# Will this change to a Trainium2 kernel pass its check?

The kernel runs 3 model parts in a row (qwen306, citri, f5) on the 8 cores of one Trainium2 chip. It is written with Tile and Bass and kept as a source tree under src/, which a build step joins into one file. The check builds it, runs it in the instruction-level simulator with the race detector on, and compares the outputs with a reference. The source before the change passes.

## The change

~~~diff
--- a/src/citri/mix.py
+++ b/src/citri/mix.py
@@ -78,7 +78,6 @@
             cond = f5.silu_cond(k, s)
         else:
             k.late.project(s, "up", 1, 2)
-            rows = late.rows(k, s, 0, 64, 1)
         sq, h = [], []
         gain = c.span(f"g_a{b}").unsqueeze(2)
         for g, cen in enumerate(joined(k, s) if b else centred(k, s)):
@@ -86,8 +85,8 @@
             sq.append(s.act(nc.scalar.activation(part("sq", g), part("cen", g), ACT.Square)))
             s.dve.need(cen)
             h.append(s.dve(nc.vector.tensor_tensor(out=part("h", g), in0=part("cen", g), in1=gain[:, 3 * g : 3 * g + 3].to_broadcast([128, 3, n]), op=ALU.mult)))
-        if b:
-            rows()
+        if b == 0:
+            late.rows(k, s, 0, 64, 5)()
         up = []
         items = [k.stream.use(s, f"cup{b}{g}") for g in range(3)]
         def project(g, tiles, k0=0, k1=CT):
@@ -184,6 +183,7 @@
                 k.late.silu(s, 2, 7)
         s.ends_at(m, ar.psum[0], ar.psum[2], *([t["yb"]] if b else []))
         if b:
+            s.sp.need(y[-1])
             residual(k, s)
         else:
             s.ends_at(kept, ar.psum[3])
--- a/src/citri/plan.py
+++ b/src/citri/plan.py
@@ -38,7 +38,7 @@
     "y1T": (21824, [P, 6, 88], BF16),
 }
 IN_RING = {"y1all": (114688, [P, 8, 768], BF16)}
-PLACES = {"cup10": WORK + 36864, "cup11": WORK + 43008, "cup12": 40960, "cdown10": 47104, "cse1": 57344, "cdown11": 114688, "cdown12": 120832}
+PLACES = {"cup10": WORK + 36864, "cup11": WORK + 43008, "cup12": 57344, "cdown10": 114688, "cdown11": 120832, "cdown12": 6144, "cse1": 12288}
 def loads(ins):
     def cut(k):
         return lambda t: t[:, 0:3072].rearrange("p (k n) -> p k n", k=k)
@@ -54,5 +54,5 @@
             (lambda t: t[0:96, 576:1344], ins[f"citri_w_ex{b}"][:, :]),
         ]
     up0, up1, up2, down0, down1, down2, se = block(1)
-    return list(block(0)), [up1, up0, up2, down0, se, down1, down2]
+    return list(block(0)), [up1, up0, up2, down0, down1, down2, se]
 
--- a/src/f5/plan.py
+++ b/src/f5/plan.py
@@ -50,8 +50,8 @@
     **{f"y2all{i}": (36864 + 4096 * i, [64, 8, WIDE], BF16) for i in range(PARTS)},
 }
 PLACES = {
-    "fqkv": 0, "fup1": 6144, "fup0": 14336, "fwo0": 57344, "fwo1": 65536,
-    "fup2": 73728, "fup3": 81920, "fdown0": 40960, "fdown1": 90112, "fdown2": 98304, "fdown3": 106496,
+    "fqkv": 0, "fup0": 15360, "fup1": 23552, "fwo0": 31744, "fwo1": 57344, "fup2": 65536, "fup3": 73728,
+    "fdown0": 81920, "fdown1": 90112, "fdown2": 98304, "fdown3": 106496,
 }
 def loads(ins):
     def cut(k, a=0, b=None):
@@ -63,5 +63,5 @@
     wo = [(f"fwo{j}", 4096, [(cut(4), rows(ins["f5_w_o"][512 * j : 512 * (j + 1), :]))]) for j in range(2)]
     up = [(f"fup{j}", 4096, [(cut(8), rows(ins["f5_w_up"][:, 512 * j : 512 * (j + 1)]))]) for j in range(4)]
     down = [(f"fdown{j}", 4096, [(cut(4), rows(ins["f5_w_down"][512 * j : 512 * (j + 1), :]))]) for j in range(4)]
-    return mod, [qkv, *up[:2], *wo, *up[2:], *down]
+    return mod, [qkv, up[0], *wo, *up[1:], *down]
 
--- a/src/qwen306/plan.py
+++ b/src/qwen306/plan.py
@@ -52,7 +52,7 @@
     "rb": (30720, [P, 128], F32),
     "y0T": (31232, [P, 8, 128], BF16),
 }
-IN_RING = {f"y0all{i}": (at, [P, 8, c1 - c0], BF16) for i, (at, (c0, c1)) in enumerate(zip((22528, 28672, 34816), PIECES))}
+IN_RING = {f"y0all{i}": (at, [P, 8, c1 - c0], BF16) for i, (at, (c0, c1)) in enumerate(zip((40960, 47104, 53248), PIECES))}
 FIRST = [f"w{w}" for w, _, _ in QKV] + [f"wo{j}" for j in range(4)]
 def loads(ins):
     def cut(k):
--- a/src/schedule.py
+++ b/src/schedule.py
@@ -42,7 +42,7 @@
     vectors(k)
     with exchange(k, q["mixRB"][:], q["mixRA"][:], sems=2) as x:
         Woven(k).run()
-        k.stream.fill("cup01")
+        k.stream.fill("cup02")
         own_x(k)
         for sem, half in enumerate("BA"):
             x.all_to_all([tuple(q[f"mix{side}{half}"][:].rearrange("p r h t -> p r (h t)") for side in "RS")], "R p S f -> S p R f", sem=sem)
@@ -52,23 +52,25 @@
     with exchange(k, q["partR0"][:], q["partR1"][:], k.t["eA"][:], sems=3) as x:
         qmlp.partner_pass(k, x)
         qmlp.finish(k)
-        k.stream.fill("cdown10")
+        k.stream.fill("cup10")
         halo.gather(k, x, 2)
 def citri(k):
     t, f = k.t, k.f
     mod = (f["mod"][:].rearrange("p (r f) -> p r f", r=8), f["modS"][:], "R p f -> S p R f")
-    with exchange(k, t["parts"][:], mod[0], sems=2) as x:
+    y0 = qwen_output.rows(k, 0, 64)
+    with exchange(k, t["parts"][:], mod[0], *(out[:, 1:] for out, _ in y0), sems=3) as x:
         block(k, 0)
-        k.stream.fill("cse1")
+        k.stream.fill("cup12")
         sums(k, x)
         x.all_gather(mod, sem=1)
-    gate(k, 0, "fup1")
+        x.to_zero(y0, sem=2)
+    gate(k, 0, "fqkv")
     entry = [(f["hA"][:].rearrange("p r k t -> p r (k t)"), f["hS"][:].rearrange("p k t -> p (k t)"), "R p f -> S p R f"), (f["rsA"][:], f["rsS"][:], "R p f -> S p R f")]
-    y0 = qwen_output.rows(k, 0, 64)
-    with exchange(k, t["parts"][:], *(out for out, _, _ in entry), *(out[:, 1:] for out, _ in y0), sems=4) as x:
+    with exchange(k, t["parts"][:], *(out for out, _, _ in entry), sems=3) as x:
         block(k, 1)
+        k.stream.fill("fup0")
+        qwen_output.store(k, "A")
         sums(k, x)
-        x.to_zero(y0, sem=3)
         gate(k, 1, None, lambda s: setup.prepare(k, s), lambda s, i, ready: setup.mean(k, s, i, ready))
         f5_attention.centre(k)
         x.gather_each(entry[0], sem=1)
@@ -87,11 +89,9 @@
     outs = [out[:, 1:] for out, _ in (*parts, *rows)]
     with exchange(k, *outs, stream="out", sems=PARTS + 1) as x:
         x.enter_zero(*outs)
-        x.to_zero(rows, sem=PARTS, entered=True)
         f5_mlp.mlp(k)
-        qwen_output.store(k, "A")
+        x.to_zero(rows, *([part] for part in parts), entered=True)
         citri_output.store(k)
         qwen_output.store(k, "B")
-        x.to_zero(*([part] for part in parts), entered=True)
     f5_output.store(k)
 
~~~

## Review

The diff moves late.rows in src/citri/mix.py from the block 1 branch to block 0 and changes its last argument from 1 to 5. Which tiles, engines and waits stand around the moved call, and what follows it in block 0?

~~~text
$ cat -n src/citri/mix.py | sed -n '55,125p'
55	        s.dve.need(done)
56	        cen = s.dve(nc.vector.tensor_tensor(out=t["cen"][:, 3 * g : 3 * g + 3, 0:n], in0=three(ar.bank(g), n), in1=t["mean"][:, 0:n].unsqueeze(1).to_broadcast([128, 3, n]), op=ALU.add))
57	        yield cen
58	    s.ends_at(done, t["dg0"], c.cols16)
59	    s.ends_at(cen, ar.psum[0], t["mean"])
60	def joined(k, s):
61	    nc, t, n = k.nc, k.t, COLS[1]
62	    for g in range(2):
63	        bank = three(k.arena.bank(AHEAD[g]), n)
64	        for i in range(3 * g, 3 * g + 3):
65	            m = s.dve(nc.vector.scalar_tensor_tensor(out=t["cen"][:, i, 0:n], in0=bank[:, i % 3, :], scalar=t["g1"][:, i : i + 1], in1=t[f"cx{g}"][:, i % 3, :], op0=ALU.mult, op1=ALU.add))
66	        cen = t["cen"][:, 3 * g : 3 * g + 3, 0:n]
67	        s.dve.need(m)
68	        m = s.dve(nc.vector.scalar_tensor_tensor(out=cen, in0=k.arena.bank(0)[:, 0:n].unsqueeze(1).to_broadcast([128, 3, n]), scalar=-BACK, in1=cen, op0=ALU.mult, op1=ALU.add))
69	        yield m
70	    s.ends_at(m, t["cx0"], t["cx1"], k.arena.psum[0])
71	def block(k, b):
72	    nc, t, c, ar = k.nc, k.t, k.consts, k.arena
73	    n = COLS[b]
74	    part = lambda name, g: t[name][:, 3 * g : 3 * g + 3, 0:n]
75	    with Section(k, f"citri_mix{b}") as s:
76	        if b == 0:
77	            layer_scale(k, s)
78	            cond = f5.silu_cond(k, s)
79	        else:
80	            k.late.project(s, "up", 1, 2)
81	            rows = late.rows(k, s, 0, 64, 1)
82	        sq, h = [], []
83	        gain = c.span(f"g_a{b}").unsqueeze(2)
84	        for g, cen in enumerate(joined(k, s) if b else centred(k, s)):
85	            s.act.need(cen)
86	            sq.append(s.act(nc.scalar.activation(part("sq", g), part("cen", g), ACT.Square)))
87	            s.dve.need(cen)
88	            h.append(s.dve(nc.vector.tensor_tensor(out=part("h", g), in0=part("cen", g), in1=gain[:, 3 * g : 3 * g + 3].to_broadcast([128, 3, n]), op=ALU.mult)))
89	        if b:
90	            rows()
91	        up = []
92	        items = [k.stream.use(s, f"cup{b}{g}") for g in range(3)]
93	        def project(g, tiles, k0=0, k1=CT):
94	            s.pe.need(items[g][1])
95	            for i in tiles:
96	                pairs = [(cols(blocks(items[g][0].t, CT)[:, kk, :], i), t["h"][:, kk, 0 : n + 1]) for kk in range(k0, k1)]
97	                m = chain(s, cols(ar.bank(4 + g), i, n + 1), pairs, [h[kk // 3] for kk in range(k0, k1)], first=not k0, more=k1 < CT)
98	            return m
99	        for k0 in (0, 3):
100	            for g in range(3):
101	                project(g, (0,), k0, k0 + 3)
102	        rest = rstd_diagonal(k, s, [t["sq"][:, i, :] for i in range(CT)], [sq[i // 3] for i in range(CT)], n, BACK, EPS, 3, t["rs"], t["diag"])
103	        next(rest)
104	        for g in range(2):
105	            up.append(s.pe(project(g, range(1, 4))))
106	        def bias(g):
107	            s.dve.need(up[g])
108	            added = ar.bank(4 + g)[:, 0 : 4 * n + 4].rearrange("p (k n) -> p k n", k=4)[:, :, n]
109	            return s.dve(nc.vector.tensor_tensor(out=t["bias"][:, 4 * g : 4 * g + 4], in0=added, in1=c.span(f"b_up{b}")[:, 4 * g : 4 * g + 4], op=ALU.add))
110	        biased = [bias(0)]
111	        rstd, m = spread(k, s, t["diag"], n, 3, next(rest))
112	        s.dve.need(m)
113	        spreaded = s.dve(nc.vector.tensor_copy(t["rstd"][:, 0:n], rstd))
114	        s.ends_at(spreaded, ar.psum[1])
115	        up.append(s.pe(project(2, range(1, 4))))
116	        for j in range(3):
117	            k.stream.free(s, f"cup{b}{j}", up[j])
118	        if b:
119	            k.late.project(s, "gate", 2, 7)
120	        else:
121	            s.pe.need(spreaded)
122	            ahead = [conv(k, s, 1, AHEAD[g], lambda i: t["xc0"][:, i, 2:], g) for g in range(2)]
123	            s.ends_at(ahead[1], t["dg1"], t["xc0"])
124	            mod = f5.modulate(k, s, ar.bank(AHEAD[1])[:, 384:390], cond)
125	        gelu, summed = [], []
~~~

Block 0 now runs the rows call with argument 5 at line 89 of the changed mix.py, just ahead of project on banks 4 to 6. From late.rows in the diff: where is it defined, and who else names rows, late or qwen_output?

~~~text
$ grep -rnE 'def rows|late\.rows|qwen_output\.|k\.late|import.*late|def store|def to_zero|y0all|def fill|def ends_at' src
src/citri/mix.py:8:from src.qwen306 import late
src/citri/mix.py:44:    k.late.project(s, "gate", 1, 4)
src/citri/mix.py:45:    k.late.silu(s, 1, 4)
src/citri/mix.py:80:            k.late.project(s, "up", 1, 2)
src/citri/mix.py:81:            rows = late.rows(k, s, 0, 64, 1)
src/citri/mix.py:119:            k.late.project(s, "gate", 2, 7)
src/citri/mix.py:183:                k.late.product(s, 1, 2)
src/citri/mix.py:184:                k.late.silu(s, 2, 7)
src/citri/output.py:15:def rows(k):
src/citri/output.py:18:def store(k):
src/citri/plan.py:45:    def rows(w):
src/schedule.py:15:from src.qwen306 import late
src/schedule.py:31:    k.late = late.Late(k)
src/schedule.py:67:    y0 = qwen_output.rows(k, 0, 64)
src/schedule.py:86:    parts, rows = [(f[f"y2all{i}"][:], f[f"y2all{i}"][:, 0]) for i in range(PARTS)], qwen_output.rows(k, 64, 128)
src/schedule.py:92:        qwen_output.store(k, "A")
src/schedule.py:94:        qwen_output.store(k, "B")
src/qwen306/output.py:3:def rows(k, lo, hi):
src/qwen306/output.py:4:    return [(y[lo:hi], y[lo:hi, 0]) for y in (k.q[f"y0all{i}"] for i in range(len(PIECES)))]
src/qwen306/output.py:5:def store(k, half):
src/qwen306/output.py:9:            y = k.q[f"y0all{i}"]
src/qwen306/mlp.py:101:    nc, q, ar, late = k.nc, k.q, k.arena, k.late
src/qwen306/plan.py:55:IN_RING = {f"y0all{i}": (at, [P, 8, c1 - c0], BF16) for i, (at, (c0, c1)) in enumerate(zip((22528, 28672, 34816), PIECES))}
src/qwen306/plan.py:60:    def rows(w):
src/qwen306/late.py:62:def rows(k, s, lo, hi, bank, ready=None):
src/qwen306/late.py:71:            m = s.act(nc.scalar.copy(q[f"y0all{i}"][lo:hi, 0], wide[lo:hi, c0:c1]))
src/qwen306/late.py:72:            s.ends_at(m, q[f"y0all{i}"])
src/common/stream.py:26:    def fill(self, last):
src/common/order.py:35:    def ends_at(self, mark, *tensors):
src/common/exchange.py:42:    def to_zero(self, *moves, sem=0, after=None, entered=False):
src/f5/output.py:3:def store(k):
src/f5/plan.py:59:    def rows(w):
src/f5/attention.py:17:        k.late.project(s, "up", 2, 4)
src/f5/attention.py:21:        k.late.product(s, 2, 4)
src/f5/attention.py:34:            k.late.down(s, half, bank)
src/f5/attention.py:35:            k.late.take(s, half, bank)
~~~

The grep put rows at src/qwen306/late.py line 62, with the y0all copy on the scalar engine at line 71. Which PSUM banks, source tiles and readiness marks does rows use?

~~~text
$ cat -n src/qwen306/late.py | sed -n '1,80p'
1	from concourse import mybir
2	from src.common.mm import blocks, chain, cols, turn_blocks
3	from src.common.order import Section
4	from src.qwen306.config import EARLY, HT, KT, LATE, PIECES
5	ALU, ACT = mybir.AluOpType, mybir.ActivationFunctionType
6	N = 2 * LATE
7	class Late:
8	    def __init__(self, k):
9	        self.k, self.marks = k, {}
10	    def mark(self, s, key, mark):
11	        self.marks[key] = s, mark
12	        return mark
13	    def need(self, s, lane, *keys):
14	        lane.need(*(m for of, m in map(self.marks.get, keys) if of is s))
15	    def four(self, bank):
16	        return self.k.arena.bank(bank)[:, 0 : 4 * N]
17	    def sil(self, g):
18	        return self.k.q[f"silL{g % 2}"]
19	    def project(self, s, name, g, bank):
20	        k, h = self.k, self.k.q["h2L"]
21	        item, loaded = k.stream.use(s, f"{name}{g}")
22	        s.pe.need(loaded)
23	        for i in range(4):
24	            m = chain(s, cols(k.arena.bank(bank), i, N), [(cols(blocks(item.t, KT)[:, kk, :], i), h[:, :, kk, :]) for kk in range(KT)])
25	        m = self.mark(s, (name, g), s.pe(m))
26	        k.stream.free(s, f"{name}{g}", m)
27	        s.ends_at(m, h)
28	        return m
29	    def silu(self, s, g, bank):
30	        nc, sil = self.k.nc, self.sil(g)
31	        self.need(s, s.act, ("gate", g))
32	        m = s.act(nc.scalar.activation(sil[:], self.four(bank), ACT.Tanh, scale=0.5))
33	        s.dve.need(m)
34	        m = self.mark(s, ("silu", g), s.dve(nc.vector.scalar_tensor_tensor(out=sil[:], in0=sil[:], scalar=1.0, in1=self.four(bank), op0=ALU.add, op1=ALU.mult)))
35	        s.ends_at(m, sil, self.k.arena.psum[bank // 2])
36	        return m
37	    def product(self, s, g, bank):
38	        hid = self.k.q["hidL"]
39	        self.need(s, s.dve, ("up", g), ("silu", g))
40	        m = s.dve(self.k.nc.vector.scalar_tensor_tensor(out=hid[:, 4 * g : 4 * g + 4, :].rearrange("p k n -> p (k n)"), in0=self.sil(g)[:], scalar=0.5, in1=self.four(bank), op0=ALU.mult, op1=ALU.mult))
41	        s.ends_at(m, hid, self.sil(g), self.k.arena.psum[bank // 2])
42	        return m
43	    def down(self, s, half, bank):
44	        k, hid = self.k, self.k.q["hidL"]
45	        items = [k.stream.use(s, f"down{j}")[0].t for j in range(HT // 4)]
46	        for i in range(4):
47	            pairs = [(cols(blocks(items[kk // 4], 4)[:, kk % 4, :], 4 * half + i), hid[:, kk, :]) for kk in range(HT)]
48	            m = chain(s, cols(k.arena.bank(bank), i, N), pairs)
49	        m = self.mark(s, ("down", half), s.pe(m))
50	        for j in range(HT // 4):
51	            k.stream.free(s, f"down{j}", m)
52	        s.ends_at(m, hid)
53	    def take(self, s, half, bank):
54	        nc, q, four = self.k.nc, self.k.q, slice(4 * half, 4 * half + 4)
55	        acc = self.four(bank).rearrange("p (k n) -> p k n", k=4)
56	        self.need(s, s.act, ("down", half))
57	        m = s.act(nc.scalar.copy(q["partSL"][:, four, :], acc[:, :, LATE:N]))
58	        s.ends_at(m, q["partSL"])
59	        s.dve.need(m)
60	        m = s.dve(nc.vector.tensor_tensor(out=q["xL"][:, four, :], in0=acc[:, :, 0:LATE], in1=q["xL"][:, four, :], op=ALU.add))
61	        s.ends_at(m, q["xL"], self.k.arena.psum[bank // 2])
62	def rows(k, s, lo, hi, bank, ready=None):
63	    nc, q = k.nc, k.q
64	    s.pe.need(ready)
65	    wide = k.arena.bank16(bank)
66	    done = s.pe(turn_blocks(s, wide, [q["y0T"][:, kk, 0:hi] for kk in range(KT)]))
67	    s.ends_at(done, q["y0T"], k.consts.ident)
68	    def take():
69	        s.act.need(done)
70	        for i, (c0, c1) in enumerate(PIECES):
71	            m = s.act(nc.scalar.copy(q[f"y0all{i}"][lo:hi, 0], wide[lo:hi, c0:c1]))
72	            s.ends_at(m, q[f"y0all{i}"])
73	        s.ends_at(m, k.arena.psum[bank // 2])
74	    return take
75	def finish(k):
76	    nc, q = k.nc, k.q
77	    with Section(k, "qwen_late") as s:
78	        m = s.dve(nc.vector.tensor_tensor(out=q["y0T"][:, :, EARLY:128], in0=q["xL"][:], in1=q["partRL"][:], op=ALU.add))
79	        s.ends_at(m, q["xL"], q["partRL"])
80	        rows(k, s, 64, 128, 6, m)()
~~~

late.py lines 65 to 73 show PE writing bank16(5), then ACT copying it out, with psum[2] ended at the last copy; mix.py line 97 then writes bank 5 again with waits on items and h. Hazards so far: bank 5 overwrite, y0all memory, stream fill order, exchange counts. From ends_at in order.py: does Section order accesses inside itself, or only the listed needs?

~~~text
$ cat -n src/common/order.py | sed -n '1,80p'
1	from typing import NamedTuple
2	class Mark(NamedTuple):
3	    lane: object
4	    n: int
5	class Lane:
6	    def __init__(self, engine, sem):
7	        self.engine, self.sem, self.n, self.seen = engine, sem, 0, {}
8	    def __call__(self, inst):
9	        inst.then_inc(self.sem, 1)
10	        self.n += 1
11	        return Mark(self, self.n)
12	    def need(self, *marks):
13	        for m in marks:
14	            if m is not None and self.seen.get(m.lane, 0) < m.n:
15	                self.engine.wait_ge(m.lane.sem, m.n)
16	                self.seen[m.lane] = m.n
17	class Section:
18	    def __init__(self, kit, name):
19	        self.kit, self.name, nc = kit, name, kit.nc
20	        self.pe = Lane(nc.tensor, kit.sems["pe"])
21	        self.act = Lane(nc.scalar, kit.sems["act"])
22	        self.dve = Lane(nc.vector, kit.sems["dve"])
23	        self.pool = Lane(nc.gpsimd, kit.sems["pool"])
24	        self.sp = Lane(nc.sync, kit.sems["sp"])
25	        self.dmas, self.ends, self.done = {}, {}, {}
26	    def __enter__(self):
27	        self.guard = self.kit.tc.tile_critical(name=self.name, done=self.done)
28	        self.guard.__enter__()
29	        return self
30	    def dma(self, sem, out, in_, engine=None):
31	        lane = self.dmas.setdefault(id(sem), Lane(None, sem))
32	        (engine or self.kit.nc.sync).dma_start(out=out, in_=in_).then_inc(sem, 16)
33	        lane.n += 16
34	        return Mark(lane, lane.n)
35	    def ends_at(self, mark, *tensors):
36	        for t in tensors:
37	            self.ends[id(t)] = (t, mark)
38	    def __exit__(self, *exc):
39	        if exc[0] is None:
40	            for t, mark in self.ends.values():
41	                self.done.setdefault((mark.lane.sem, mark.n), []).append(t[:])
42	            for lane in (self.pe, self.act, self.dve, self.pool, self.sp, *self.dmas.values()):
43	                if lane.n:
44	                    self.done.setdefault((lane.sem, lane.n), [])
45	        return self.guard.__exit__(*exc)
~~~

order.py lines 12 to 16 and 35 to 44 show that the waits order.py itself places come from need, while ends_at stores tensor and mark in ends, from which __exit__ fills done. So bank 5 hangs on PE's waits. From chain, turn_blocks and cols in late.py and COLS, AHEAD, PIECES: where are they defined, and with which values?

~~~text
$ grep -rnE '^def (chain|turn_blocks|cols|blocks|turn)\b|^(COLS|AHEAD|PIECES|CT|KT|EARLY|LATE|WORK)\b.*=|def bank|bank16|COLS, |COLS =|PIECES =|y0T"?\]' src
src/citri/mix.py:5:from src.citri.config import A_AT, AHEAD, B_AT, C, COLS, CT, EPS, HT, TAPS
src/citri/config.py:5:COLS = (92, 88)
src/citri/config.py:10:AHEAD = (3, 7)
src/citri/output.py:8:    turned = s.pe(turn_blocks(s, ar.bank16(6), [t["y1T"][:, i, :] for i in range(CT)]))
src/citri/output.py:12:        m = s.act(nc.scalar.copy(t["y1all"][0:88, 0], ar.bank16(6)[0:88, 0:768]))
src/citri/gate.py:6:from src.citri.config import AHEAD, COLS, CT, POSITIONS, WARM
src/citri/halo.py:22:    nc.vector.tensor_copy(xc[:, :, 4:68], q["y0T"][:, 0:6, 0:64])
src/citri/halo.py:23:    nc.vector.tensor_copy(xc[:, :, 76:92], q["y0T"][:, 0:6, 64:80])
src/citri/halo.py:33:    s.ends_at(m, xc, q["y0T"], t["eA"])
src/qwen306/config.py:3:KT = D // 128
src/qwen306/config.py:10:EARLY, LATE = 80, 48
src/qwen306/config.py:13:PIECES = (0, 384), (384, 768), (768, 1024)
src/qwen306/mlp.py:118:            y.append(s.dve(nc.vector.tensor_tensor(out=q["y0T"][:, c0:c1, 0:EARLY], in0=acc, in1=q["x2T"][:, c0:c1, 0:EARLY], op=ALU.add)))
src/qwen306/mlp.py:127:        s.ends_at(y[-1], q["x2T"], q["y0T"])
src/qwen306/attention.py:6:EARLY = 3
src/qwen306/late.py:65:    wide = k.arena.bank16(bank)
src/qwen306/late.py:66:    done = s.pe(turn_blocks(s, wide, [q["y0T"][:, kk, 0:hi] for kk in range(KT)]))
src/qwen306/late.py:67:    s.ends_at(done, q["y0T"], k.consts.ident)
src/qwen306/late.py:78:        m = s.dve(nc.vector.tensor_tensor(out=q["y0T"][:, :, EARLY:128], in0=q["xL"][:], in1=q["partRL"][:], op=ALU.add))
src/qwen306/qkv.py:46:        bank = self.k.arena.bank16(TURN_X[i % 2])
src/qwen306/qkv.py:144:        bank = self.k.arena.bank16(TURN_HEADS)[:, 0:384]
src/qwen306/oproj.py:16:    turned = s.pe(turn_blocks(s, ar.bank16(4), [cols(q["xo"], kk) for kk in range(KT)]))
src/qwen306/oproj.py:19:    return s.act(nc.scalar.copy(q["xoT"][:].rearrange("p k n -> p (k n)"), ar.bank16(4)))
src/common/mm.py:1:def chain(s, acc, pairs, ready=None, first=True, more=False):
src/common/mm.py:7:def blocks(t, k):
src/common/mm.py:9:def cols(ap, i, n=128):
src/common/mm.py:11:def turn_blocks(s, bank, sources):
src/common/arena.py:6:WORK = KEEP + 8192
src/common/arena.py:26:    def bank(self, i):
src/common/arena.py:28:    def bank16(self, i):
src/common/consts.py:48:        t = self.kit.arena.bank16(bank)[:, 0:n]
src/common/attend.py:22:            bank = self.k.arena.bank16(4 + b // 4)
src/common/attend.py:37:            dst, src = self.probT[:, t % 2, 256 * b : 256 * end], self.k.arena.bank16(4 + b // 4)[:, 0 : 256 * (end - b)]
src/common/attend.py:39:    def bank(self, t):
src/common/attend.py:54:        s, mix, acc = self.s, self.t["mix"][:, t % 2, :], self.k.arena.bank16(6 + t % 2)[:, 528:784]
src/f5/mlp.py:123:        rows = ar.bank16(TURN[part])[0:64, 0:WIDE]
src/f5/setup.py:19:    s.dve.need(s.pe(turn_blocks(s, ar.bank16(7), [f["cnat"][:, j, i, :] for j in range(2) for i in range(4)])))
src/f5/setup.py:20:    m = s.dve(nc.vector.tensor_copy(f["c32"][:].rearrange("p j n -> p (j n)"), ar.bank16(7)[0:32, :]))
src/f5/attention.py:136:        bank = self.k.arena.bank16(6 + i % 2)[:, 512:640]
src/f5/attention.py:142:        nc, f, s, bank = self.k.nc, self.f, self.s, self.k.arena.bank16(5)
~~~

The question of order on bank 5 stays open: late.py line 2 imports chain, cols and turn_blocks from src.common.mm. Which engine waits does chain add for a write to a bank, and which columns does cols select?

~~~text
$ cat -n src/common/mm.py | sed -n '1,60p'
1	def chain(s, acc, pairs, ready=None, first=True, more=False):
2	    for i, (lhs, rhs) in enumerate(pairs):
3	        if ready:
4	            s.pe.need(ready[i])
5	        m = s.kit.nc.tensor.matmul(acc, lhs, rhs, start=first and i == 0, stop=not more and i == len(pairs) - 1)
6	    return m
7	def blocks(t, k):
8	    return t[:].rearrange("p (k n) -> p k n", k=k)
9	def cols(ap, i, n=128):
10	    return ap[:, n * i : n * i + n]
11	def turn_blocks(s, bank, sources):
12	    at = 0
13	    for x in sources:
14	        rows, width = x.shape[1], x.shape[0]
15	        m = s.kit.nc.tensor.transpose(bank[0:rows, at : at + width], x, s.kit.consts.ident[0:width, 0:width])
16	        at += width
17	    return m
~~~

The mm.py lines show that chain adds just the marks in ready, here h[0] for kk 0 to 2, and that cols(bank 5, 0, 93) starts at column 0. The other wait is items[1][1] at mix.py line 94. From stream.use: what does that mark stand for, and how does fill order the loads that the diff moved?

~~~text
$ cat -n src/common/stream.py | sed -n '1,70p'
1	from src.common.arena import BF16, P, RING
2	from src.common.order import Section
3	SEMS = 12
4	SHORT = 1024
5	class Item:
6	    def __init__(self, name, cols, parts, long):
7	        self.name, self.cols, self.parts, self.long = name, cols, parts, long
8	        self.at = self.t = self.sem = self.mark = self.section = self.freed = None
9	class Stream:
10	    def __init__(self, kit):
11	        self.kit = kit
12	        self.sems = [kit.tc.alloc_semaphore(f"ring{i}") for i in range(SEMS)]
13	        self.items, self.order, self.issued, self.head = {}, [], 0, 0
14	    def plan(self, loads, elsewhere={}, long=()):
15	        for name, cols, parts in loads:
16	            self.items[name] = item = Item(name, cols, parts, name in long)
17	            item.at, item.sem = elsewhere.get(name), self.sems[len(self.order) % SEMS]
18	            if item.at is None:
19	                item.at = self.head if self.head + 2 * cols <= RING else 0
20	                self.head = item.at + (2 * cols + 31) // 32 * 32
21	            item.t = self.kit.arena.at(f"w_{name}", [P, cols], BF16, item.at)
22	            self.order.append(item)
23	    def overwritten(self, item):
24	        end = item.at + 2 * item.cols
25	        return [o for o in self.order[: self.order.index(item)] if o.at < end and item.at < o.at + 2 * o.cols]
26	    def fill(self, last):
27	        with Section(self.kit, f"stream_{last}") as s:
28	            self.pump(s, last)
29	    def pump(self, s, last, engine=None):
30	        while self.issued < len(self.order):
31	            item = self.order[self.issued]
32	            self.issued += 1
33	            for before in self.overwritten(item):
34	                assert before.freed, f"{item.name} would overwrite {before.name}, still in use"
35	                if before.freed[0] is s:
36	                    s.sp.need(before.freed[1])
37	            for out, src in self.pieces(item):
38	                item.mark = s.dma(item.sem, out, src, engine)
39	            item.section = s
40	            s.ends_at(item.mark, item.t)
41	            if item.name == last:
42	                return item
43	    def pieces(self, item):
44	        for view, src in item.parts:
45	            out = view(item.t)
46	            n = out.shape[-1]
47	            halves = [(0, n // 2), (n // 2, n)] if 2 * n > SHORT and not item.long else [(0, n)]
48	            for c0, c1 in halves:
49	                yield out[..., c0:c1], src[..., c0:c1]
50	    def use(self, s, name):
51	        item = self.items[name]
52	        assert item.section is not None, f"{name} is not loaded yet"
53	        return item, (item.mark if item.section is s else None)
54	    def free(self, s, name, mark):
55	        self.items[name].freed = (s, mark)
56	        s.ends_at(mark, self.items[name].t)
~~~

stream.py line 53 returns the load mark when section s issued the load, else None, so it covers no ACT copy. Lines 33 to 34 and 52 refuse an unfreed or unloaded item, so the moved fills could be refused. From the schedule hunk: in which order do fills, blocks, gates and stores run around the changed lines?

~~~text
$ cat -n src/schedule.py | sed -n '36,97p'
36	    f5(k)
37	def qwen(k):
38	    q = k.q
39	    start(k)
40	    k.rank(POOL)
41	    k.stream.fill("down0")
42	    vectors(k)
43	    with exchange(k, q["mixRB"][:], q["mixRA"][:], sems=2) as x:
44	        Woven(k).run()
45	        k.stream.fill("cup01")
46	        own_x(k)
47	        for sem, half in enumerate("BA"):
48	            x.all_to_all([tuple(q[f"mix{side}{half}"][:].rearrange("p r h t -> p r (h t)") for side in "RS")], "R p S f -> S p R f", sem=sem)
49	    k.rank(DVE)
50	    k.rank(SP)
51	    qmlp.own_pass(k)
52	    with exchange(k, q["partR0"][:], q["partR1"][:], k.t["eA"][:], sems=3) as x:
53	        qmlp.partner_pass(k, x)
54	        qmlp.finish(k)
55	        k.stream.fill("cdown10")
56	        halo.gather(k, x, 2)
57	def citri(k):
58	    t, f = k.t, k.f
59	    mod = (f["mod"][:].rearrange("p (r f) -> p r f", r=8), f["modS"][:], "R p f -> S p R f")
60	    with exchange(k, t["parts"][:], mod[0], sems=2) as x:
61	        block(k, 0)
62	        k.stream.fill("cse1")
63	        sums(k, x)
64	        x.all_gather(mod, sem=1)
65	    gate(k, 0, "fup1")
66	    entry = [(f["hA"][:].rearrange("p r k t -> p r (k t)"), f["hS"][:].rearrange("p k t -> p (k t)"), "R p f -> S p R f"), (f["rsA"][:], f["rsS"][:], "R p f -> S p R f")]
67	    y0 = qwen_output.rows(k, 0, 64)
68	    with exchange(k, t["parts"][:], *(out for out, _, _ in entry), *(out[:, 1:] for out, _ in y0), sems=4) as x:
69	        block(k, 1)
70	        sums(k, x)
71	        x.to_zero(y0, sem=3)
72	        gate(k, 1, None, lambda s: setup.prepare(k, s), lambda s, i, ready: setup.mean(k, s, i, ready))
73	        f5_attention.centre(k)
74	        x.gather_each(entry[0], sem=1)
75	        f5_attention.norm(k, lambda s: citri_output.own_rows(k, s))
76	        x.gather_each(entry[1], sem=2, wait=True)
77	def f5(k):
78	    f, q, rows = k.f, k.q, citri_output.rows(k)
79	    with exchange(k, f["mA"][:], q["partRL"][:], *(out[:, 1:] for out, _ in rows), sems=3) as x:
80	        x.to_partner((q["partRL"][:], q["partSL"][:]), sem=1)
81	        x.to_zero(rows, sem=2)
82	        f5_attention.qkv(k)
83	        f5_attention.attention(k)
84	        x.all_to_all([(f["mA"][:], f["mS"][:])], "R p S t -> S p R t")
85	    late.finish(k)
86	    parts, rows = [(f[f"y2all{i}"][:], f[f"y2all{i}"][:, 0]) for i in range(PARTS)], qwen_output.rows(k, 64, 128)
87	    outs = [out[:, 1:] for out, _ in (*parts, *rows)]
88	    with exchange(k, *outs, stream="out", sems=PARTS + 1) as x:
89	        x.enter_zero(*outs)
90	        x.to_zero(rows, sem=PARTS, entered=True)
91	        f5_mlp.mlp(k)
92	        qwen_output.store(k, "A")
93	        citri_output.store(k)
94	        qwen_output.store(k, "B")
95	        x.to_zero(*([part] for part in parts), entered=True)
96	    f5_output.store(k)
~~~

With the diff, block 0 writes y0all before block 1, store A comes after block 1, and late.finish copies rows 64 to 128 (late.py line 80). Thus what block 0 writes from 40960 on is still to be read at store A. From the IN_RING hunk in qwen306/plan.py: which weights does this plan place, and can up, gate and down items lie in that range?

~~~text
$ cat -n src/qwen306/plan.py | sed -n '48,85p'
48	    "silL1": (28256, [P, 8 * LATE], F32),
49	    "xL": (6656, [P, 8, LATE], F32),
50	    "partSL": (49152, [P, 8, LATE], BF16),
51	    "partRL": (50688, [P, 8, LATE], BF16),
52	    "rb": (30720, [P, 128], F32),
53	    "y0T": (31232, [P, 8, 128], BF16),
54	}
55	IN_RING = {f"y0all{i}": (at, [P, 8, c1 - c0], BF16) for i, (at, (c0, c1)) in enumerate(zip((22528, 28672, 34816), PIECES))}
56	FIRST = [f"w{w}" for w, _, _ in QKV] + [f"wo{j}" for j in range(4)]
57	def loads(ins):
58	    def cut(k):
59	        return lambda t: t[:].rearrange("p (k n) -> p k n", k=k)
60	    def rows(w):
61	        return w.rearrange("(k p) n -> p k n", p=P)
62	    out = [(f"w{w}", 8 * n, [(cut(8), ins[f"qwen306_w_{w}"].rearrange("(p k) n -> p k n", k=8))]) for w, _, n in QKV]
63	    for j in range(4):
64	        out.append((f"wo{j}", 4096, [(cut(4), rows(ins["qwen306_w_o"][512 * j : 512 * (j + 1), :]))]))
65	    for j in range(GROUPS):
66	        for w in ("gate", "up"):
67	            out.append((f"{w}{j}", 4096, [(cut(8), rows(ins[f"qwen306_w_{w}"][:, 512 * j : 512 * (j + 1)]))]))
68	    for j in range(GROUPS):
69	        out.append((f"down{j}", 4096, [(cut(4), rows(ins["qwen306_w_down"][512 * j : 512 * (j + 1), :]))]))
70	    return out
~~~

The printed lines list wq-type items, wo, gate, up and down, each of 4096 columns bar the first, placed by head in stream.py line 19 unless elsewhere says otherwise; their offsets are not in those lines. From GROUPS, QKV and RING there: what are their values, and how are IN_RING and the plans handed on?

~~~text
$ grep -rnE '^GROUPS|^QKV|^RING|GROUPS =|stream\.plan|IN_RING|^KEEP|^D\b|^D,|^HT|elsewhere|def at\(|tile_from|tc\.tile|self\.psum =|race|\(\"w[qkv]|\(\"[qkv]\"|D =' src
src/citri/config.py:10:AHEAD = (3, 7)
src/citri/plan.py:40:IN_RING = {"y1all": (114688, [P, 8, 768], BF16)}
src/main.py:8:    spec |= {f"f5_w_{n}": (None, EIGHT) for n in ("q", "k", "v", "mod")}
src/main.py:9:    return spec | {f"f5_b_{n}": (EIGHT,) for n in ("q", "k", "v", "mod")}
src/schedule.py:24:    k.q = plan(qplan.TABLE, "q") | plan(qplan.IN_RING, "q", 0)
src/schedule.py:25:    k.t = plan(cplan.TABLE, "c") | plan(cplan.IN_RING, "c", 0)
src/schedule.py:28:    k.stream.plan([*qplan.loads(k.ins), *blocks[0], *mod], long=qplan.FIRST)
src/schedule.py:29:    k.stream.plan(blocks[1], cplan.PLACES)
src/schedule.py:30:    k.stream.plan(rest, fplan.PLACES)
src/qwen306/config.py:1:D, TOK, HEAD, HID = 1024, 1024, 128, 3072 // 2
src/qwen306/config.py:5:HT = HID // 128
src/qwen306/config.py:6:GROUPS = HID // 512
src/qwen306/plan.py:3:QKV = (("q", 0, 256), ("k", 256, 128), ("v", 384, 128))
src/qwen306/plan.py:55:IN_RING = {f"y0all{i}": (at, [P, 8, c1 - c0], BF16) for i, (at, (c0, c1)) in enumerate(zip((22528, 28672, 34816), PIECES))}
src/common/arena.py:4:RING = 126 * 1024
src/common/arena.py:5:KEEP = RING
src/common/arena.py:15:        self.psum = [nc.alloc_psum_tensor(f"pair{i}", [P, 1024], F32) for i in range(4)]
src/common/arena.py:16:    def at(self, name, shape, dtype, offset):
src/common/stream.py:14:    def plan(self, loads, elsewhere={}, long=()):
src/common/stream.py:17:            item.at, item.sem = elsewhere.get(name), self.sems[len(self.order) % SEMS]
src/common/order.py:27:        self.guard = self.kit.tc.tile_critical(name=self.name, done=self.done)
src/build.py:155:LOADED = {}
src/f5/config.py:1:D, KT = 1024, 8
src/f5/setup.py:71:    for j, (n, scale) in enumerate((("q", 1.0), ("k", SCALE), ("v", 1.0))):
~~~

GROUPS is 1536/512=3 and RING 126*1024, so by the printed sizes gate0 and up0 lie at 40960 to 57344, where cup12 and cdown10 of the old plan already demanded freed items. One open hazard is bank 5. From centred in mix.py: which waits does PE meet before line 99, and does DVE's h[0] follow any ACT read of bank 5?

~~~text
$ cat -n src/citri/mix.py | sed -n '12,59p'
12	    for i in range(10 * part, 10 * part + 10):
13	        m = s.dve(k.nc.vector.tensor_scalar(out=k.t[f"dg{b}"][:, i, :], in0=k.consts.ident[:], scalar1=k.consts.col(f"taps{b}", i), scalar2=None, op0=ALU.mult))
14	    s.ends_at(m, k.t[f"dg{b}"], k.consts.cols[1], k.consts.ident)
15	def sums(k, x):
16	    x.all_gather((k.t["parts"][:], k.t["part"][:], "R p f -> S p R f"))
17	def y_of(k, b, i):
18	    n = COLS[b]
19	    return cols(k.arena.bank(0), i, n + 2)[:, 0:n] if i < 3 else k.arena.bank((1, 5, 4)[i - 3])[:, 0:n]
20	def three(bank, n):
21	    return bank[:, 0 : 3 * n].rearrange("p (k n) -> p k n", k=3)
22	def conv(k, s, b, bank, x, g):
23	    n, dg = COLS[b], k.t[f"dg{b}"]
24	    for i in range(3 * g, 3 * g + 3):
25	        m = chain(s, cols(k.arena.bank(bank), i % 3, n), [(dg[:, j * CT + i, :], x(i)[:, j : j + n]) for j in range(TAPS)])
26	    return s.pe(m)
27	def layer_scale(k, s):
28	    nc, t, c = k.nc, k.t, k.consts
29	    for b in (0, 1):
30	        m = s.dve(nc.vector.tensor_scalar(out=t["lsh"][:, b, :], in0=c.span(f"ls{b}"), scalar1=0.5, scalar2=None, op0=ALU.mult))
31	    s.dve.need(m)
32	    for b in (0, 1):
33	        m = s.dve(nc.vector.tensor_tensor(out=t["lsb"][:, b, :], in0=t["lsh"][:, b, :], in1=c.span(f"b_down{b}"), op=ALU.mult))
34	    s.ends_at(m, t["lsh"], t["lsb"])
35	def last_column(k, s, b):
36	    n = COLS[b]
37	    m = s.dve(k.nc.vector.tensor_copy(k.t["h"][:, :, n : n + 1], k.consts.span(f"b_a{b}").unsqueeze(2)))
38	    s.ends_at(m, k.t["h"])
39	    return m
40	def centred(k, s):
41	    nc, t, c, ar, n = k.nc, k.t, k.consts, k.arena, COLS[0]
42	    xc, tap = t["xc0"], c.where["taps0"][1]
43	    own = own_columns(k, s)
44	    k.late.project(s, "gate", 1, 4)
45	    k.late.silu(s, 1, 4)
46	    s.pe.need(own)
47	    wide = lambda i: c.cols16[:, tap + i : tap + i + 1].to_broadcast([128, 128])
48	    m = chain(s, ar.bank(2)[:, 0:n], [(wide(j * CT + i), xc[:, i, j : j + n]) for i in range(CT) for j in range(TAPS)])
49	    s.act.need(s.pe(m))
50	    m = s.act(nc.scalar.activation(t["mean"][:, 0:n], ar.bank(2)[:, 0:n], ACT.Copy, scale=-1.0 / C))
51	    s.dve.need(m)
52	    last_column(k, s, 0)
53	    for g in range(2):
54	        done = conv(k, s, 0, g, lambda i: xc[:, i, :], g)
55	        s.dve.need(done)
56	        cen = s.dve(nc.vector.tensor_tensor(out=t["cen"][:, 3 * g : 3 * g + 3, 0:n], in0=three(ar.bank(g), n), in1=t["mean"][:, 0:n].unsqueeze(1).to_broadcast([128, 3, n]), op=ALU.add))
57	        yield cen
58	    s.ends_at(done, t["dg0"], c.cols16)
59	    s.ends_at(cen, ar.psum[0], t["mean"])
~~~

centred orders DVE behind the bank 4 silu and the mean copy on bank 2; these lines show no ACT read of bank 5 before h[0], so no wait covers the rows copies. From exchange.py, which the earlier grep named at line 42: how does to_zero number semaphores when rows and parts go in one list, and what must be entered first?

~~~text
$ cat -n src/common/exchange.py | sed -n '1,80p'
1	from contextlib import contextmanager
2	from concourse import mybir
3	from concourse.replica_groups import CoreAddress, get_dma_mask_from_physical, logical_to_physical_core_id
4	ALL = [list(range(8))]
5	@contextmanager
6	def exchange(k, *outs, stream=None, sems=1):
7	    with k.tc.collective(replica_groups=ALL, shared_outs=list(outs), sems=sems, stream=stream, alternate_barrier_sems=True) as cc:
8	        yield Group(k, cc)
9	class Group:
10	    def __init__(self, k, cc):
11	        self.k, self.cc = k, cc
12	    def all_to_all(self, pairs, pattern, sem=0):
13	        inc = sum(self.cc.remote_dma_broadcast_einops(out, src, remote_sem=self.cc.sems[sem], rearrange=pattern) for out, src in pairs)
14	        self.cc.wait_inc(self.cc.sems[sem], inc, acquire=[out for out, _ in pairs])
15	    def all_gather(self, *moves, sem=0):
16	        inc = sum(self.cc.remote_dma_broadcast_einops(out, src, remote_sem=self.cc.sems[sem], repeat=pattern) for out, src, pattern in moves)
17	        self.cc.wait_inc(self.cc.sems[sem], inc, acquire=[out for out, _, _ in moves])
18	    def gather_each(self, *moves, sem=0, wait=False):
19	        for got, (out, src, pattern) in zip(self.cc.sems[sem:], moves):
20	            inc = self.cc.remote_dma_broadcast_einops(out, src, remote_sem=got, repeat=pattern)
21	            self.cc.wait_inc(got, inc, acquire=[out], block_collective=wait and out is moves[-1][0])
22	    def arms(self):
23	        for arm in self.k.tc.SwitchCoreId([mybir.EngineType.Pool]):
24	            rank, me = arm.logical % 8, arm.pa.phys
25	            def route(to, frm=me, arm=arm, rank=rank):
26	                phys = logical_to_physical_core_id(arm.logical - rank + to, arm.node_id_4)
27	                at = CoreAddress.from_physical(phys)
28	                return dict(pid=at.pnc, routing_id=at.rid, dma_engine_mask=get_dma_mask_from_physical(frm, phys))
29	            yield arm, rank, route
30	    def to_partner(self, *moves, sem=0):
31	        for _, rank, route in self.arms():
32	            way = route(rank ^ 1)
33	            for got, (out, src) in zip(self.cc.sems[sem:], moves):
34	                self.cc.remote_dma(out, src, remote_sem=got, **way)
35	            inc = way["dma_engine_mask"].bit_count()
36	        for got, (out, _) in zip(self.cc.sems[sem:], moves):
37	            self.cc.wait_inc(got, inc, acquire=[out])
38	    def enter_zero(self, *outs):
39	        for _, rank, _ in self.arms():
40	            if not rank:
41	                self.cc.wait_entry_barrier(synchronizes=list(outs))
42	    def to_zero(self, *moves, sem=0, after=None, entered=False):
43	        for arm, rank, route in self.arms():
44	            if not rank and not entered:
45	                self.cc.wait_entry_barrier(synchronizes=[out[:, 1:] for move in moves for out, _ in move])
46	            for got, move in zip(self.cc.sems[sem:], moves):
47	                if rank:
48	                    way = route(0)
49	                    sent = {} if after is None else dict(local_sem=self.cc.sems[after])
50	                    for out, src in move:
51	                        self.cc.remote_dma(out[:, rank], src, remote_sem=got, **way, **sent)
52	                    if sent:
53	                        self.cc.wait_inc(sent["local_sem"], len(move) * way["dma_engine_mask"].bit_count(), acquire_for_writing=[src for _, src in move], block_collective=True)
54	                else:
55	                    peers = [logical_to_physical_core_id(arm.logical + r, arm.node_id_4) for r in range(1, 8)]
56	                    inc = sum(route(0, frm=p)["dma_engine_mask"].bit_count() for p in peers)
57	                    self.cc.wait_inc(got, inc * len(move), acquire=[out[:, 1:] for out, _ in move])
~~~

The exchange lines showed that to_zero gives each move its own semaphore from sem upward, so rows take 0 and the PARTS parts take 1 to PARTS of PARTS+1. Bank 5 remains: matmul at mix.py line 97 against the copies at late.py line 71. Which result does the check give on the changed kernel?

## Verdict

1. The change moves late.rows(0, 64) from block 1, bank 1, to block 0, bank 5, shifts y0all and weights in the ring, and renumbers sends.
2. Bank 5, before: block 1 used bank 1, and project wrote banks 4 to 6, so the copies did not share a bank with project.
3. Bank 5, now: PE transposes y0T into bank16(5); ACT copies partitions 0 to 63 out (late.py 66 to 72). PE then runs project(1, (0,), 0, 3), which writes columns 0 to 92 of bank 5 (mix.py 97, n+1 = 93), that is bytes 0 to 371, inside the 768 bytes of the first copy.
4. Of PE's waits there, items[1][1] is a load mark or None (stream.py 53), and h[0] is a DVE mark that precedes the copies. order.py 12 to 16 adds a wait just for named marks; chain in mm.py names only the marks in ready. ends_at acts at Section exit. Nothing orders ACT's read before PE's write: it should fire.
5. Ring: gate0 and up0 fill 40960 to 57344, where old cup12 and cdown10 were already loaded before block 0; y0all ends at 57344, where new cup12 starts. No refusal was found, but the section frees in block 0's end were not all read.
6. Exchange: rows use semaphore 0, parts 1 to PARTS; the f5 mlp side and mix.py 186 (s.sp.need) were not read and stay open with less weight.
7. Step 3 weighs most: data race.

Forecast: data race.

## The check

~~~text
tile_stack_qwen306_citri_f5.py: 34 modules, 2115 lines
E   concourse.bass_interp.WorkerRaceCondition: Worker process crashed during simulation: 1 (exit code 1), 2 (exit code 1), 3 (exit code 1), 4 (exit code 1), 5 (exit code 1), 6 (exit code 1), 7 (exit code 1), 8 (exit code 1)
E   Worker 1 raised bass_rust.PsumBankConflict: PSUM bank conflict (core 0): Activation READ(pair2) and the earlier PE WRITE(pair2) both use PSUM bank 5, partitions 0-31, and nothing orders them: the earlier instruction is PE instruction #1534 and engine Activation is only synchronized with PE instructions through #1521. Two engines may not access one 2048-byte PSUM bank within the same 32-partition quadrant at the same time, reads included and whether or not their bytes overlap (here partitions 0-127 on PE and 0-63 on Activation): the bank is one single-ported RAM per partition and the hardware does not arbitrate. On trn2 the NEFF runs to completion and NRT reports TRAINIUM_NC_ERROR_TYPE_PSUM_COLLISION (NRT_EXEC_COMPLETED_WITH_ERR, code 1004), a colliding read can return corrupted data and a colliding Activation or DVE write is mostly dropped; measured for every pairing of a PE write, an Activation read or write and a DVE read or write in one block, clean across quadrants and across banks. Order the two with a semaphore wait, or put them on different banks. (neuron-cc's scheduler fe
E   Prior Instruction I-4958 :  PE Matmult out=[dt.float32@pair2_set+512:[[1024, 128], [1, 93]]] in=[dt.bfloat16@timed_kernel/c_h_190_set+282:[[564, 128], [1, 93]], dt.bfloat16@timed_kernel/w_cup01_278_set+1536:[[3072, 128], [1, 128]]] start_tensor_calc=False stop_tensor_calc=False tile_size=(128, 128) tile_position=(0, 0)  layer=timed_kernel
E   Current Instruction I-4941 : ACT TensorCopy wait:S[DMAHOSTGEN2_88]>=48 out=[dt.bfloat16@timed_kernel/q_y0all0_173_set:[[3072, 64], [1, 384]]] in=[dt.bfloat16@pair2_set+1024:[[2048, 64], [1, 384]]]  update:S[lane_act]++1 layer=timed_kernel
E   Prior WRITE AP: PhysicalAccessPattern(ap=[[1024, 128], [1, 93]], offset=512, dtype=dt.float32, dynamic_ap_info=None, memref='pair2', memsetref='pair2_set', shape_register=None, bass_ap=None)
E   Current READ AP: PhysicalAccessPattern(ap=[[2048, 64], [1, 384]], offset=1024, dtype=dt.bfloat16, dynamic_ap_info=None, memref='pair2', memsetref='pair2_set', shape_register=None, bass_ap=None)
E   Prior Instruction Traceback:
E     File "test_sim_stack_qwen306_citri_f5.py", line 1161, in test_tile_stack_qwen306_citri_f5
E       _rtest()
E     File "test_sim_stack_qwen306_citri_f5.py", line 867, in test_tile_stack_qwen306_citri_f5
E       _ret = tile_stack_qwen306_citri_f5_kernel(tc, ins, outs)
E     File "src/main.py:12, in tile_stack_qwen306_citri_f5_kernel
E       schedule__run(common_kit__Kit(tc, ins, outs, stack))
E     File "src/schedule.py:35, in schedule__run
E       schedule__citri(k)
E     File "src/schedule.py:62, in schedule__citri
E       citri_mix__block(k, 0)
E     File "src/citri/mix.py:100, in citri_mix__block
E       project(g, (0,), k0, k0 + 3)
E     File "src/citri/mix.py:96, in project
E       m = common_mm__chain(s, common_mm__cols(ar.bank(4 + g), i, n + 1), pairs, [h[kk // 3] for kk in range(k0, k1)], first=not k0, more=k1 < citri_config__CT)
E     File "src/common/mm.py:5, in common_mm__chain
E       m = s.kit.nc.tensor.matmul(acc, lhs, rhs, start=first and i == 0, stop=not more and i == len(pairs) - 1)
E   Current Instruction Traceback:
E     File "test_sim_stack_qwen306_citri_f5.py", line 1161, in test_tile_stack_qwen306_citri_f5
E       _rtest()
E     File "test_sim_stack_qwen306_citri_f5.py", line 867, in test_tile_stack_qwen306_citri_f5
E       _ret = tile_stack_qwen306_citri_f5_kernel(tc, ins, outs)
E     File "src/main.py:12, in tile_stack_qwen306_citri_f5_kernel
E       schedule__run(common_kit__Kit(tc, ins, outs, stack))
E     File "src/schedule.py:35, in schedule__run
E       schedule__citri(k)
E     File "src/schedule.py:62, in schedule__citri
E       citri_mix__block(k, 0)
E     File "src/citri/mix.py:89, in citri_mix__block
E       qwen306_late__rows(k, s, 0, 64, 5)()
E     File "src/qwen306/late.py:71, in take
E       m = s.act(nc.scalar.copy(q[f"y0all{i}"][lo:hi, 0], wide[lo:hi, c0:c1]))
E   (The other workers' errors are in this exception's `raised`, and on stderr.)
1 failed
~~~

## Finding the cause

The check reported a PsumBankConflict: ACT copies at late.py line 71 read bank 5 while PE instruction 1534, a project matmul into bank 5, is unordered with them. One way out is a bank that nothing else uses while the copies run; the message also names a semaphore wait. Which banks does the rest of block 0 write after project, and what does PE wait for before each?

~~~text
$ cat -n src/citri/mix.py | sed -n '102,181p'
102	        next(rest)
103	        for g in range(2):
104	            up.append(s.pe(project(g, range(1, 4))))
105	        def bias(g):
106	            s.dve.need(up[g])
107	            added = ar.bank(4 + g)[:, 0 : 4 * n + 4].rearrange("p (k n) -> p k n", k=4)[:, :, n]
108	            return s.dve(nc.vector.tensor_tensor(out=t["bias"][:, 4 * g : 4 * g + 4], in0=added, in1=c.span(f"b_up{b}")[:, 4 * g : 4 * g + 4], op=ALU.add))
109	        biased = [bias(0)]
110	        rstd, m = spread(k, s, t["diag"], n, 3, next(rest))
111	        s.dve.need(m)
112	        spreaded = s.dve(nc.vector.tensor_copy(t["rstd"][:, 0:n], rstd))
113	        s.ends_at(spreaded, ar.psum[1])
114	        up.append(s.pe(project(2, range(1, 4))))
115	        for j in range(3):
116	            k.stream.free(s, f"cup{b}{j}", up[j])
117	        if b:
118	            k.late.project(s, "gate", 2, 7)
119	        else:
120	            s.pe.need(spreaded)
121	            ahead = [conv(k, s, 1, AHEAD[g], lambda i: t["xc0"][:, i, 2:], g) for g in range(2)]
122	            s.ends_at(ahead[1], t["dg1"], t["xc0"])
123	            mod = f5.modulate(k, s, ar.bank(AHEAD[1])[:, 384:390], cond)
124	        gelu, summed = [], []
125	        pre = [t[f"pre{g}"][:, :, 0:n] if g < 2 else t["cen"][:, 0:4, 0:n] for g in range(3)]
126	        for g in range(3):
127	            if g:
128	                biased.append(bias(g))
129	            s.dve.need(up[g], spreaded, h[1], sq[1])
130	            m = s.dve(nc.vector.tensor_tensor(out=pre[g], in0=ar.bank(4 + g)[:, 0 : 4 * n + 4].rearrange("p (k n) -> p k n", k=4)[:, :, 0:n], in1=t["rstd"][:, 0:n].unsqueeze(1).to_broadcast([128, 4, n]), op=ALU.mult))
131	            s.act.need(m, biased[g])
132	            for i in range(4 * g, 4 * g + 4):
133	                out = nc.scalar.activation(t["hid"][:, i, 0:n], pre[g][:, i % 4, :], ACT.Gelu_apprx_tanh, bias=t["bias"][:, i : i + 1])
134	            gelu.append(s.act(out))
135	        s.ends_at(m, t["rstd"], ar.psum[3])
136	        s.ends_at(gelu[1], t["pre0"], t["pre1"])
137	        s.ends_at(gelu[2], t["bias"], t["cen"])
138	        for g in range(3):
139	            four = slice(4 * g, 4 * g + 4)
140	            s.dve.need(gelu[g])
141	            for e, at in enumerate((slice(A_AT[b], A_AT[b] + 64), slice(B_AT[b], B_AT[b] + 16))):
142	                m = s.dve(nc.vector.tensor_reduce(out=t["sums"][:, four, e], in_=t["hid"][:, four, at], axis=AX.X, op=ALU.add))
143	            s.dve.need(m)
144	            summed.append(s.dve(nc.vector.tensor_copy(t["hid"][:, four, n : n + 2], t["sums"][:, four, :])))
145	        s.ends_at(summed[2], t["sums"])
146	        downs = [k.stream.use(s, f"cdown{b}{j}") for j in range(3)]
147	        w = lambda kk, i: cols(blocks(downs[kk // 4][0].t, 4)[:, kk % 4, :], i)
148	        first, pooled = ar.bank(0)[:, 0 : 3 * n + 6], ar.bank(4)[:, 0:6]
149	        def add(acc, i, g, c0, last):
150	            for kk in range(4 * g, 4 * g + 4):
151	                m = nc.tensor.matmul(acc, w(kk, i), t["hid"][:, kk, c0 : n + 2], start=False, stop=last and kk == HT - 1)
152	            return m
153	        y = []
154	        for g in range(3):
155	            s.pe.need(summed[g], downs[g][1])
156	            for acc in (first, pooled) if g == 0 else ():
157	                nc.tensor.matmul(acc, ar.warm[:, 0:128], ar.warm[:, 0 : acc.shape[1]], start=True, stop=False)
158	            for i in range(3):
159	                m = add(cols(first, i, n + 2), i, g, 0, i == 2)
160	            y = [s.pe(m)] * 3 if g == 2 else []
161	            for i in range(3):
162	                m = add(cols(pooled, i, 2), i + 3, g, n, i == 2)
163	        pool = s.pe(m)
164	        for i in range(3, CT - 1):
165	            y.append(s.pe(chain(s, y_of(k, b, i), [(w(kk, i), t["hid"][:, kk, 0:n]) for kk in range(HT)])))
166	        if b == 0:
167	            kept = after(k, s, ahead, mod)
168	        s.dve.need(pool)
169	        for h0, acc in enumerate((first.rearrange("p (i e) -> p i e", i=3)[:, :, n : n + 2], pooled.rearrange("p (i e) -> p i e", i=3))):
170	            m = s.dve(nc.vector.tensor_reduce(out=t["part"][:, 3 * h0 : 3 * h0 + 3], in_=acc, axis=AX.X, op=ALU.add))
171	        s.ends_at(m, t["part"])
172	        s.pe.need(m)
173	        s.act.need(m)
174	        y.append(s.pe(chain(s, y_of(k, b, CT - 1), [(w(kk, CT - 1), t["hid"][:, kk, 0:n]) for kk in range(HT)])))
175	        for i in range(CT):
176	            s.act.need(y[i])
177	            out = t["yb"][:, i, 0:n] if b else t[f"y16{i // 3}"][:, i % 3, 0:n]
178	            m = s.act(nc.scalar.activation(out, y_of(k, b, i), ACT.Identity, scale=t["lsh"][:, b, i : i + 1], bias=t["lsb"][:, b, i : i + 1]))
179	            if b == 0 and i % 3 == 2:
180	                m = blank_outside(k, s, m, i // 3)
181	            if b and i == 0:
~~~

Lines 102 to 181 show the banks passed; the definitions of some callees are still unread. From rstd_diagonal, spread, silu_cond and own_columns, named in the printed mix.py: where are they defined?

~~~text
$ grep -rnE 'def (rstd_diagonal|spread|silu_cond|own_columns|modulate|residual)\b' src
src/citri/mix.py:202:def residual(k, s):
src/citri/halo.py:19:def own_columns(k, s):
src/common/norm.py:9:def rstd_diagonal(k, s, squares, ready, n, back, eps, bank, rs, diag, idle=0, spare=None):
src/common/norm.py:28:def spread(k, s, diag, n, bank, ready):
src/f5/setup.py:28:def silu_cond(k, s):
src/f5/setup.py:37:def modulate(k, s, acc, ready):
~~~

Bank 1 in block 0 is read by cen[1] in centred and next written at mix.py line 165 through y_of for i equal to 3, after summed, which follows gelu on ACT. The grep put rstd_diagonal and spread in src/common/norm.py. Do they touch bank 1 between, or just the bank passed, 3?

~~~text
$ cat -n src/common/norm.py | sed -n '1,45p'
1	from concourse import mybir
2	from src.common.warm import warm
3	ALU = mybir.AluOpType
4	def mean_over_width(k, s, acc, tiles, ready):
5	    for i, t in enumerate(tiles):
6	        s.pe.need(ready[i * len(ready) // len(tiles)] if ready else None)
7	        m = k.nc.tensor.matmul(acc, k.consts.ones[:], t, start=i == 0, stop=i == len(tiles) - 1)
8	    return s.pe(m)
9	def rstd_diagonal(k, s, squares, ready, n, back, eps, bank, rs, diag, idle=0, spare=None):
10	    nc, c = k.nc, k.consts
11	    sums = k.arena.bank(bank)[0 : squares[0].shape[1], 0:1]
12	    for i, t in enumerate(squares):
13	        s.pe.need(ready[i])
14	        m = nc.tensor.matmul(sums, t, c.ones[:, 0:1], start=i == 0, stop=i == len(squares) - 1)
15	    m = s.pe(m)
16	    s.ends_at(m, c.ones)
17	    s.dve.need(m)
18	    warm(k, s, idle, spare)
19	    m = s.dve(nc.vector.tensor_scalar(out=rs[0:n, :], in0=sums[0:n, :], scalar1=back, scalar2=eps, op0=ALU.mult, op1=ALU.add))
20	    s.pool.need(m)
21	    m = s.pool(nc.gpsimd.tensor_tensor(out=rs[0:n, :], in0=rs[0:n, :], in1=c.minus_half[0:n, :], op=ALU.pow))
22	    s.ends_at(m, c.minus_half)
23	    yield m
24	    s.dve.need(m)
25	    m = s.dve(nc.vector.tensor_scalar(out=diag[0:n, 0:n], in0=c.ident32[0:n, 0:n], scalar1=rs[0:n, :], scalar2=None, op0=ALU.mult))
26	    s.ends_at(m, rs, c.ident32)
27	    yield m
28	def spread(k, s, diag, n, bank, ready):
29	    wide = k.arena.bank(bank)[:, 0:n]
30	    s.pe.need(ready)
31	    m = s.pe(k.nc.tensor.matmul(wide, k.consts.ones32[0:n, :], diag[0:n, 0:n], start=True, stop=True))
32	    s.ends_at(m, diag, k.consts.ones32, k.arena.psum[bank // 2])
33	    return wide, m
34	def spread_rstd(k, s, squares, ready, n, back, eps, bank, rs, diag, idle=0, spare=None):
35	    _, m = rstd_diagonal(k, s, squares, ready, n, back, eps, bank, rs, diag, idle, spare)
36	    return spread(k, s, diag, n, bank, m)
~~~

norm.py lines 11 and 29 use the bank passed, which is 3 here, and line 13 waits for sq marks, which precede the copies on ACT, so spreaded would not order copies from bank 7. The grep put silu_cond and modulate in src/f5/setup.py. Does either write or read bank 1 inside block 0?

~~~text
$ cat -n src/f5/setup.py | sed -n '14,56p'
14	    for odd, fill in ((1, 1.0), (0, -1.0)):
15	        half = f["turn"][:].rearrange("p (i e) -> p i e", e=2)[:, :, odd]
16	        turn = s.pool(nc.gpsimd.affine_select(out=half, in_=half, pattern=[[-2, 64]], compare_op=ALU.not_equal, fill=fill, base=odd - 1, channel_multiplier=1))
17	    wide = f["spread"][:].rearrange("p (h i e) -> p h i e", h=2, e=2)
18	    spread = s.pool(nc.gpsimd.affine_select(out=wide, in_=wide, pattern=[[0, 2], [-1, 32], [0, 2]], compare_op=ALU.not_equal, fill=1.0, base=0, channel_multiplier=1))
19	    s.dve.need(s.pe(turn_blocks(s, ar.bank16(7), [f["cnat"][:, j, i, :] for j in range(2) for i in range(4)])))
20	    m = s.dve(nc.vector.tensor_copy(f["c32"][:].rearrange("p j n -> p (j n)"), ar.bank16(7)[0:32, :]))
21	    for j, n in enumerate(("cosT", "sinT")):
22	        yield
23	        s.pe.need(m, spread)
24	        s.dve.need(s.pe(nc.tensor.matmul(ar.bank(7), f["spread"][:], f["c32"][:, j, :], start=True, stop=True)))
25	        m = s.dve(nc.vector.tensor_copy(f[n][:], ar.bank(7)))
26	    s.ends_at(turn, f["turn"])
27	    s.ends_at(m, f["spread"], f["cnat"], f["c32"], f["cosT"], f["sinT"], ar.psum[3])
28	def silu_cond(k, s):
29	    nc, f, cond = k.nc, k.f, k.consts.span("f5_cond")
30	    m = s.act(nc.scalar.activation(f["th"][:], cond, ACT.Tanh, scale=0.5))
31	    s.dve.need(m)
32	    m = s.dve(nc.vector.scalar_tensor_tensor(out=f["th"][:], in0=f["th"][:], scalar=1.0, in1=cond, op0=ALU.add, op1=ALU.mult))
33	    s.dve.need(m)
34	    m = s.dve(nc.vector.tensor_scalar(out=f["sc16"][:], in0=f["th"][:], scalar1=0.5, scalar2=None, op0=ALU.mult))
35	    s.ends_at(m, f["th"], f["sc16"], k.consts.cols[2])
36	    return m
37	def modulate(k, s, acc, ready):
38	    f = k.f
39	    s.pe.need(ready)
40	    w = [k.stream.use(s, f"fmod{j}") for j in range(2)]
41	    s.pe.need(*[loaded for _, loaded in w])
42	    for i in range(6):
43	        m = chain(s, acc[:, i : i + 1], [(cols(blocks(w[kk // 4][0].t, 4)[:, kk % 4, :], i), f["sc16"][:, kk : kk + 1]) for kk in range(KT)])
44	    last = s.pe(m)
45	    for j in range(2):
46	        k.stream.free(s, f"fmod{j}", last)
47	    s.ends_at(last, f["sc16"])
48	    return last
49	def keep(k, s, acc, done):
50	    s.dve.need(done)
51	    m = s.dve(k.nc.vector.tensor_tensor(out=k.f["modS"][:], in0=acc, in1=k.consts.span("f5_b_mod"), op=ALU.add))
52	    s.ends_at(m, k.f["modS"], k.consts.cols[2])
53	    return m
54	def derived(k, s):
55	    nc, f, c = k.nc, k.f, k.consts
56	    for j, (scale, gate, bias) in enumerate(((SCALE_A, GATE_A, "f5_b_o"), (SCALE_M, GATE_M, "f5_b_down"))):
~~~

silu_cond and modulate show no use of bank 1; modulate writes the acc passed in, bank 7 at mix.py line 123. Bank 1 is thus free from cen[1] to line 165. Does the kernel pass when rows uses bank 1 and PE waits for h[1] first?

The check names a PsumBankConflict on bank 5: the ACT copy of late.py line 71 reads partitions 0 to 63 while PE, in a project matmul into cols(bank(5), 0, 93), writes the bank. The diff set this off by calling late.rows(k, s, 0, 64, 5)() before project. PE transposes y0T into bank 5, take names that mark alone for ACT, and PE goes on to project(1, (0,), ...), which waits for items[1][1] and h marks; neither follows the copies. Bank 1 has its last earlier reader in cen[1], which DVE finishes before h[1]; its next writer is y_of for i equal to 3 at line 165, after summed, which waits for gelu, which follows the copies on ACT.

~~~diff
--- a/src/citri/mix.py
+++ b/src/citri/mix.py
@@ -86,7 +86,7 @@
             s.dve.need(cen)
             h.append(s.dve(nc.vector.tensor_tensor(out=part("h", g), in0=part("cen", g), in1=gain[:, 3 * g : 3 * g + 3].to_broadcast([128, 3, n]), op=ALU.mult)))
         if b == 0:
-            late.rows(k, s, 0, 64, 5)()
+            late.rows(k, s, 0, 64, 1, h[1])()
         up = []
         items = [k.stream.use(s, f"cup{b}{g}") for g in range(3)]
         def project(g, tiles, k0=0, k1=CT):
~~~

The bank 5 conflict should be gone, since rows no longer shares a bank with project and bank 1 is ordered on both sides by h[1] and summed. The kernel likely passes; an error in the parts of the ring or exchange changes not read remains possible.

~~~text
tile_stack_qwen306_citri_f5.py: 34 modules, 2115 lines
Relative error of output 0 in the simulator: 3.166e-03
Relative error of output 1 in the simulator: 3.677e-03
Relative error of output 2 in the simulator: 4.510e-03
1 passed
~~~

## Why

In src/citri/mix.py the change calls late.rows(k, s, 0, 64, 5)() in block 0 just before project. PE transposes y0T into bank 5, ACT copies it to y0all (late.py line 71), and project's cup01 matmuls write bank 5 after waiting for h marks, which follow none of those copies. The check printed PsumBankConflict on bank 5 between a y0all0 copy and a cup01 matmul. With bank 1 and ready mark h[1] together the kernel passed, so the runs do not isolate whether h[1] was needed.

In these runs the copies failed on bank 5, which PE rewrote with no wait on them, and held on bank 1, whose next PE write, through y_of, waits for summed, which waits for gelu instructions that ACT issues after the copies.

Read before the verdict: src/citri/mix.py:55-125, src/qwen306/late.py:1-80, src/common/order.py:1-80, src/common/mm.py:1-60, src/common/stream.py:1-70, src/schedule.py:36-97, src/qwen306/plan.py:48-85, src/citri/mix.py:12-59, src/common/exchange.py:1-80.
